# Will this change to a Trainium2 kernel pass its check?

The kernel runs 3 model parts in a row (gte, moonl, ernie) on the 8 cores of one Trainium2 chip. It is written with Tile and Bass and kept as a source tree under src/, which a build step joins into one file. The check builds it, runs it in the instruction-level simulator with the race detector on, and compares the outputs with a reference. The source before the change passes.

## The change

~~~diff
--- a/src/common/arena.py
+++ b/src/common/arena.py
@@ -3,16 +3,16 @@
 from src.common.base import BF, F32, P, nbytes
 BANK = 2048
 ZONES = {
-    "const": 11264,
+    "const": 12288,
     "early": 44608,
     "late": 17920,
     "mid": 43136,
     "cache": 33792,
     "act_a": 14080,
-    "act_b": 23040,
+    "act_b": 22016,
 }
 RINGS = {
-    "soft_p": (1280, 3), "soft_t": (1280, 3), "soft_stat": (32, 6), "ln_sq": (1024, 2), "ln_stat": (32, 4),
+    "soft_p": (1280, 3), "soft_t": (1280, 3), "soft_stat": (32, 6), "ln_sq": (1024, 2), "ln_stat": (64, 4),
     "rsqrt": (32, 4), "rope_t": (1536, 2), "rows32": (2048, 3), "rows16": (1024, 2), "ffn_act": (1024, 2), "moonl_kr": (256, 2),
 }
 def room(shape, dtype):
--- a/src/common/attend.py
+++ b/src/common/attend.py
@@ -1,6 +1,7 @@
 from dataclasses import dataclass
 from typing import Any
 from src.common.base import ACTF, ALU, AXIS, BF, F32, P
+from src.common.warm import warm
 @dataclass
 class Tile:
     q: Any
@@ -17,6 +18,8 @@
     pieces = 2 if t.n > 512 else 1
     w = t.n // pieces
     ps = k.arena.banks(t.kind, [P, 2 if t.kind == "pair" else 1, 512], F32)
+    if t.kind == "pair":
+        warm(k, ps[:, 0, :], 1)
     for i in range(pieces):
         k.pe.matmul(ps[0 : t.rows, i, 0:w], lhsT=t.q, rhs=t.kT[:, i * w : (i + 1) * w], start=True, stop=t.diagonal is None)
     if t.diagonal is not None:
--- a/src/common/consts.py
+++ b/src/common/consts.py
@@ -61,6 +61,7 @@
         self.s, self.not_s = self.parity[:, 0:1], self.parity[:, 1:2]
         self.minus_half = arena.sb("minus_half", [P, 1], F32, zone="const")
         self.ones = arena.sb("ones", [1, P], zone="const")
+        self.zeros = arena.sb("zeros", [P, 512], zone="const")
         self.first = (tile[:, 0 : 2 * P], shared[:, 0 : 2 * P])
         self.rest = [(tile[:, 2 * P :], shared[:, 2 * P :]), (ftile[:], f[:, :])]
         self.core = lambda pid: (ptile[:], per[ds(pid * P, P), :])
@@ -70,6 +71,7 @@
         k.dve.tensor_copy(self.s, bits[:])
         k.dve.tensor_scalar(out=self.not_s, in0=self.s, scalar1=-1.0, scalar2=1.0, op0=ALU.mult, op1=ALU.add)
     def fill(self, k):
+        k.dve.memset(self.zeros[:], 0.0)
         k.pool.memset(self.minus_half[:], -0.5)
         k.pool.memset(self.ones[:], 1.0)
 
--- a/src/common/ffn.py
+++ b/src/common/ffn.py
@@ -1,4 +1,5 @@
 from src.common.base import ALU, BF, F32, P
+from src.common.warm import warm
 def gated_down(k, name, wgu, wd, sizes, chunks, xT, f, func, dim, source):
     a, n, nb = k.arena, 8 * f, f // 16
     zone = f"act_{name[-1]}"
@@ -6,6 +7,8 @@
     at = 0
     for m, size in enumerate(sizes):
         ps = a.banks("pair", [P, 2, 512], F32)
+        if m == 0:
+            warm(k, ps[:, 0, :], 6)
         for i in range(2):
             view = ps[0:size, i, 0:n].rearrange("p (r t) -> p r t", r=8)
             for c in range(chunks):
--- a/src/common/norms.py
+++ b/src/common/norms.py
@@ -8,21 +8,22 @@
     k.pool.tensor_tensor(out=root, in0=var, in1=k.c.minus_half[0:rows, :], op=ALU.pow)
     return root
 def layer_norm(k, fold, ps, dim, eps, out):
-    a, n, w = k.arena, fold.rows, fold.width
-    x = a.ring("rows32", [P, 384], F32)[0:n, 0:w]
-    st = a.ring("ln_stat", [P, 3], F32)
-    total, neg, square = (st[0:n, i : i + 1] for i in range(3))
-    k.dve.tensor_scalar(out=x, in0=ps[0:n, 0:w], scalar1=1.0, scalar2=0.0, op0=ALU.mult, op1=ALU.add, accum_out=total)
+    a, n, w, count = k.arena, fold.rows, fold.width, fold.groups
+    st = a.ring("ln_stat", [P, 12], F32)
+    col = lambda i: st[0:n, i : i + 1]
+    k.dve.bn_stats(out=st[0:n, 0:6], in_=ps[0:n, 0:w])
+    k.dve.bn_aggr(out=st[0:n, 6:8], in_=st[0:n, 0:6])
     yield
-    sums = token_sums(k, fold, total)
-    k.dve.tensor_scalar(out=neg, in0=sums[0:n, :], scalar1=-1.0 / dim, scalar2=None, op0=ALU.mult)
-    sq = a.ring("ln_sq", [P, 512], BF)
-    k.act.activation(out=sq[0:n, 0:w], in_=x, func=ACTF.Square, bias=neg, accum_out=square)
+    sums = token_sums(k, fold, st[0:n, 6:8])
+    mean, off, square = col(8), col(9), col(10)
+    k.dve.tensor_scalar(out=mean, in0=sums[0:n, 0:1], scalar1=1.0 / count, scalar2=None, op0=ALU.mult)
+    k.dve.tensor_tensor(out=off, in0=col(6), in1=mean, op=ALU.subtract)
+    k.dve.scalar_tensor_tensor(out=square, in0=off, scalar=off, in1=col(7), op0=ALU.mult, op1=ALU.add)
     yield
     sums = token_sums(k, fold, square)
-    rstd = rsqrt(k, sums[0:n, :], 1.0 / dim, eps)
+    rstd = rsqrt(k, sums[0:n, :], 1.0 / count, eps)
     yield
-    k.dve.tensor_scalar(out=out, in0=x, scalar1=neg, scalar2=rstd, op0=ALU.add, op1=ALU.mult)
+    k.dve.tensor_scalar(out=out, in0=ps[0:n, 0:w], scalar1=mean, scalar2=rstd, op0=ALU.subtract, op1=ALU.mult)
 def rms_norm(k, fold, x, dim, eps, out):
     n, w = fold.rows, fold.width
     sq = k.arena.ring("ln_sq", [P, 512], BF)
--- a/src/common/out.py
+++ b/src/common/out.py
@@ -12,5 +12,5 @@
             for j in range(fold.groups):
                 lo = fold.stride * j + 16 * i + first
                 dst = out[row : row + 8 * m, fold.cols(j)].rearrange("(r a) c -> r a c", a=m)
-                k.stream.load(out=dst, in_=buf[:, lo : lo + m, :])
+                k.sp.dma_start(out=dst, in_=buf[:, lo : lo + m, :])
 
--- /dev/null
+++ b/src/common/warm.py
@@ -0,0 +1,5 @@
+from src.common.base import P
+def warm(k, ps, n):
+    for _ in range(n):
+        k.pe.matmul(ps[:, 0:512], lhsT=k.c.zeros[:, 0:P], rhs=k.c.zeros[:], start=True, stop=True)
+
--- a/src/gte/load.py
+++ b/src/gte/load.py
@@ -1,29 +1,32 @@
 from types import SimpleNamespace
-from src.common.base import ACTF, P
+from src.common.base import ACTF, P, ds
 from src.gte.config import HIDDEN, KC
 def begin(k):
-    a, sp, ins, c = k.arena, k.sp, k.ins, k.c
+    a, sp, pool, ins, c = k.arena, k.sp, k.pool, k.ins, k.c
     g = k.g = SimpleNamespace()
     g.x = a.sb("gte_x", [P, 5, 768], zone="early")
-    g.w3 = a.sb("gte_w3", [P, 3, KC, 192], zone="early")
+    g.w = a.sb("gte_w", [P, 3, KC, P], zone="early")
     g.brow = a.sb("gte_brow", [1, 3, 192], zone="early")
     g.cs = a.sb("gte_cs", [P, 2, 5, 32], zone="early")
     k.act.preload_act_table(ACTF.Exp)
-    sp.dma_start(out=c.first[0], in_=c.first[1])
+    k.act.dma_start(out=c.pid[:], in_=k.nc.partition_id_tensor[0:1, 0:1].broadcast_to([P, 1]))
     w = {n: ins[f"gte_w_{n}"][:, :].rearrange("(c p) n -> p c n", p=P) for n in "kqv"}
     x = ins["gte_x"][P:640, :].rearrange("(b p) n -> p b n", p=P)
+    shared = lambda i: sp.dma_start(out=g.w[:, i, :, 64:128], in_=w["kqv"[i]][:, :, 64:128])
+    sp.dma_start(out=c.first[0], in_=c.first[1])
     sp.dma_start(out=g.x[:, 0, :], in_=x[:, 0, :])
     sp.dma_start(out=g.x[:, 1:3, :], in_=x[:, 1:3, :])
-    sp.dma_start(out=g.w3[:, 0], in_=w["k"])
+    shared(0)
     sp.dma_start(out=g.x[:, 3, :], in_=x[:, 3, :])
     sp.dma_start(out=g.x[:, 4, :], in_=ins["gte_x"][0:P, :])
-    for i, n in ((1, "q"), (2, "v")):
-        sp.dma_start(out=g.w3[:, i], in_=w[n])
-    k.act.dma_start(out=c.pid[:], in_=k.nc.partition_id_tensor[0:1, 0:1].broadcast_to([P, 1]))
+    shared(1)
+    shared(2)
     for i, n in enumerate(("cos", "sin")):
-        k.act.dma_start(out=g.cs[:, i], in_=ins[f"gte_{n}"][:, :].rearrange("(b p) e -> p b e", p=P))
+        pool.dma_start(out=g.cs[:, i], in_=ins[f"gte_{n}"][:, :].rearrange("(b p) e -> p b e", p=P))
+    parity = pool.partition_id() % 2
     for i, n in enumerate("kqv"):
-        k.act.dma_start(out=g.brow[0:1, i, :], in_=ins[f"gte_b_{n}"][:].unsqueeze(0))
+        pool.dma_start(out=g.w[:, i, :, 0:64], in_=w[n][:, :, ds(parity * P, 64)])
+        pool.dma_start(out=g.brow[0:1, i, :], in_=ins[f"gte_b_{n}"][:].unsqueeze(0))
 def weights(k):
     a, ins, g, load = k.arena, k.ins, k.g, k.stream
     g.wo = a.sb("gte_wo", [P, 8, 768], zone="early")
@@ -43,7 +46,7 @@
 def release(k, stage):
     a = k.arena
     if stage == "attention":
-        a.free(*(f"gte_{n}" for n in ("xT", "w3", "brow", "cs", "cosT", "sinT", "kT", "qT", "qsh", "v", "bias", "bv")))
+        a.free(*(f"gte_{n}" for n in ("xT", "w", "brow", "cs", "cosT", "sinT", "kT", "qT", "qsh", "v", "bias", "bv")))
         a.drop_ring("gte_raw")
     elif stage == "mix":
         a.free("gte_x", "gte_wo")
--- a/src/gte/qkv.py
+++ b/src/gte/qkv.py
@@ -1,6 +1,7 @@
 from src.common.base import ACTF, ALU, BF, F32, P
 from src.common.consts import runs
 from src.common.rope import rotate
+from src.common.warm import warm
 from src.gte.config import KC
 def transpose_block(k, b):
     g = k.g
@@ -10,11 +11,6 @@
     cols = slice(b * P, (b + 1) * P)
     k.dve.tensor_copy(g.xT[:, 0:3, cols], pt[:, 0:3, :])
     k.act.copy(g.xT[:, 3:6, cols], pt[:, 3:6, :])
-def own_head(k, i):
-    g, c = k.g, k.c
-    own = g.w3[:, i, :, 0:64]
-    k.dve.tensor_scalar(out=own, in0=own, scalar1=c.not_s, scalar2=None, op0=ALU.mult)
-    k.dve.scalar_tensor_tensor(out=own, in0=g.w3[:, i, :, 128:192], scalar=c.s, in1=own, op0=ALU.mult, op1=ALU.add)
 def table(k, i, t):
     pt = k.arena.banks("one", [P, 5, P], BF)
     for b in range(5):
@@ -30,13 +26,18 @@
             col = slice(2 * j + i, 2 * j + i + 1)
             k.pe.matmul(ps[0:64, col], lhsT=g.brow[0:1, i, lo : lo + 64], rhs=c.ident[0:1, 0:1], start=True, stop=True)
             k.pe.matmul(ps[64:128, col], lhsT=g.brow[0:1, i, 64:128], rhs=c.ident[0:1, 0:1], start=True, stop=True)
-    k.dve.tensor_scalar(out=g.bias[:, 2:4], in0=ps[:, 0:2], scalar1=c.not_s, scalar2=None, op0=ALU.mult)
-    k.dve.scalar_tensor_tensor(out=g.bias[:, 0:2], in0=ps[:, 2:4], scalar=c.s, in1=g.bias[:, 2:4], op0=ALU.mult, op1=ALU.add)
-    k.dve.tensor_scalar(out=g.bias[:, 1:2], in0=g.bias[:, 1:2], scalar1=0.125, scalar2=None, op0=ALU.mult)
+    both = k.arena.ring("rsqrt", [P, 4], F32)
+    k.act.copy(both[:], ps[:])
+    pool = k.pool
+    pool.tensor_scalar(out=both[:, 0:2], in0=both[:, 0:2], scalar1=c.not_s, scalar2=None, op0=ALU.mult)
+    pool.tensor_scalar(out=both[:, 2:4], in0=both[:, 2:4], scalar1=c.s, scalar2=None, op0=ALU.mult)
+    pool.tensor_tensor(out=g.bias[:, 0:2], in0=both[:, 0:2], in1=both[:, 2:4], op=ALU.add)
+    pool.tensor_scalar(out=g.bias[:, 1:2], in0=g.bias[:, 1:2], scalar1=0.125, scalar2=None, op0=ALU.mult)
     row = g.brow[0:1, 2, :]
-    k.dve.tensor_scalar(out=g.bv[0:1, 64:128], in0=row[:, 0:64], scalar1=c.not_s[0:1], scalar2=None, op0=ALU.mult)
-    k.dve.scalar_tensor_tensor(out=g.bv[0:1, 0:64], in0=row[:, 128:192], scalar=c.s[0:1], in1=g.bv[0:1, 64:128], op0=ALU.mult, op1=ALU.add)
-    k.dve.tensor_copy(g.bv[0:1, 64:128], row[:, 64:128])
+    pool.tensor_scalar(out=row[:, 0:64], in0=row[:, 0:64], scalar1=c.not_s[0:1], scalar2=None, op0=ALU.mult)
+    pool.tensor_scalar(out=row[:, 128:192], in0=row[:, 128:192], scalar1=c.s[0:1], scalar2=None, op0=ALU.mult)
+    pool.tensor_tensor(out=g.bv[0:1, 0:64], in0=row[:, 0:64], in1=row[:, 128:192], op=ALU.add)
+    pool.tensor_copy(g.bv[0:1, 64:128], row[:, 64:128])
 def pieces(out, half):
     if half:
         return [(out[:, 320:640], slice(0, 320))]
@@ -53,17 +54,18 @@
     def product(i, h):
         ps = a.banks("pair", [P, 320], F32)
         for kc in range(KC):
-            k.pe.matmul(ps[:], lhsT=g.w3[:, i, kc, 0:P], rhs=g.xT[:, kc, 320 * h : 320 * h + 320], start=kc == 0, stop=kc == KC - 1)
+            k.pe.matmul(ps[:], lhsT=g.w[:, i, kc, :], rhs=g.xT[:, kc, 320 * h : 320 * h + 320], start=kc == 0, stop=kc == KC - 1)
         raws[i, h] = a.ring("gte_raw", [P, 320])
         k.act.activation(out=raws[i, h][:], in_=ps[:], func=ACTF.Identity, bias=g.bias[:, i : i + 1], scale=(1.0, 0.125)[i])
     def turned(i, h):
         out, cols = (g.kT, g.qT)[i], slice(320 * h, 320 * h + 320)
         rotate(k, pieces(out, h) if i else [(out[:, cols], slice(0, 320))], raws[i, h][:], g.cos[:, cols], g.sin[:, cols], c.swap_gte)
+    warm(k, a.banks("pair", [P, 512], F32), 8)
     transpose_block(k, 0)
     table(k, 0, g.cos)
+    warm(k, a.banks("pair", [P, 512], F32), 3)
     transpose_block(k, 1)
     biases(k)
-    own_head(k, 0)
     transpose_block(k, 2)
     table(k, 1, g.sin)
     product(0, 0)
@@ -71,16 +73,14 @@
     transpose_block(k, 4)
     turned(0, 0)
     product(0, 1)
-    own_head(k, 1)
     product(1, 0)
     turned(0, 1)
     product(1, 1)
-    own_head(k, 2)
     turned(1, 0)
     for b in range(5):
         ps = a.banks("one", [P, P], F32)
         for kc in range(KC):
-            k.pe.matmul(ps[:], lhsT=g.xT[:, kc, b * P : (b + 1) * P], rhs=g.w3[:, 2, kc, 0:P], start=kc == 0, stop=False)
+            k.pe.matmul(ps[:], lhsT=g.xT[:, kc, b * P : (b + 1) * P], rhs=g.w[:, 2, kc, :], start=kc == 0, stop=False)
         k.pe.matmul(ps[:], lhsT=c.ones[0:1, :], rhs=g.bv[0:1, :], start=False, stop=True)
         k.act.copy(g.v[:, b, :], ps[:])
         if b == 0:
--- a/src/schedule.py
+++ b/src/schedule.py
@@ -22,15 +22,17 @@
 from src.moonl.config import CHUNKS as MOONL_CHUNKS
 A, B = CHUNKS
 MA, MB = MOONL_CHUNKS
-def together(*gens):
+def together(*gens, steps=None):
     results, live = [None] * len(gens), dict(enumerate(gens))
     while live:
         for i, gen in list(live.items()):
-            try:
-                next(gen)
-            except StopIteration as stop:
-                results[i] = stop.value
-                del live[i]
+            for _ in range(steps[i] if steps else 1):
+                try:
+                    next(gen)
+                except StopIteration as stop:
+                    results[i] = stop.value
+                    del live[i]
+                    break
     return results
 def finish(gen):
     return together(gen)[0]
@@ -97,42 +99,38 @@
         return (yield from attend(k, "moonl_a", rows_out, tiles, 1))
     mixed_a, sums_b = together(chain_a(), ffn_b)
     gte_load.release(k, "ffn")
-    bufs = [rows.send(k, "gte_a", A.fold, y_a)]
-    keys = ernie_keys.prepare(k)
-    some(keys, 6)
-    (mx_a, mh_a), y_b, _ = together(moonl_mix.chunk(k, MA, mixed_a, A.fold, y_a), gte_ffn.finish(k, B, x_b, sums_b), keys)
+    finish(ernie_keys.prepare(k))
+    (mx_a, mh_a), y_b = together(moonl_mix.chunk(k, MA, mixed_a, A.fold, y_a), gte_ffn.finish(k, B, x_b, sums_b))
     gte_load.release(k, "norms")
     full_b = finish(moonl_pre.chunk(k, MB, B.fold, y_b))
     sums_a = finish(moonl_ffn.chunk(k, MA, mh_a))
-    bufs.append(rows.send(k, "gte_b", B.fold, y_b))
+    bufs = [rows.send(k, f"gte_{ch.name}", ch.fold, y) for ch, y in ((A, y_a), (B, y_b))]
     finish(moonl_qkv.chunk(k, MB, full_b))
     moonl_load.release(k, "qkv")
     rows_b, tiles_b = moonl_attention.chunk(k, MB)
-    some(tiles_b, 1)
+    some(tiles_b, 2)
     y1_a = moonl_ffn.finish(k, MA, mx_a, sums_a)
     ernie_qkv.gather_rows(k, y1_a)
     some(tiles_b, 2)
+    for ch, buf in zip(CHUNKS, bufs):
+        rows.store(k, ch.fold, buf, ch.blocks, lambda b: ROWS[b], k.outs[0])
+    project = ernie_qkv.project(k)
+    mixed_b, _ = together(attend(k, "moonl_b", rows_b, tiles_b, 3), project)
+    moonl_load.release(k, "attention")
+    buf_a = rows.send(k, "moonl_a", MA.fold, y1_a)
+    rows.store(k, MA.fold, buf_a, MA.blocks, lambda b: 128 * b, k.outs[1])
+    attention = ernie_attention.run(k)
+    some(attention, 2)
+    mx_b, mh_b = finish(moonl_mix.chunk(k, MB, mixed_b, B.fold, y_b))
     def tail():
-        yield from ernie_qkv.project(k)
-        yield from ernie_attention.run(k)
+        yield from attention
         yield from ernie_mix.project(k)
         yield from ernie_ffn.run(k)
     def chain_b():
-        mixed = yield from attend(k, "moonl_b", rows_b, tiles_b, 3)
-        moonl_load.release(k, "attention")
-        yield
-        yield
-        mx, mh = yield from moonl_mix.chunk(k, MB, mixed, B.fold, y_b, late=True)
-        yield
-        yield
-        sums = yield from moonl_ffn.chunk(k, MB, mh, late=True)
-        y = moonl_ffn.finish(k, MB, mx, sums)
-        return y, rows.send(k, "moonl_b", MB.fold, y)
-    buf_a = rows.send(k, "moonl_a", MA.fold, y1_a)
-    _, (y1_b, buf_b) = together(tail(), chain_b())
+        sums = yield from moonl_ffn.chunk(k, MB, mh_b, late=True)
+        y = moonl_ffn.finish(k, MB, mx_b, sums)
+        return rows.send(k, "moonl_b", MB.fold, y)
+    _, buf_b = together(tail(), chain_b(), steps=(1, 2))
     ernie_ffn.total(k)
-    for ch, buf in zip(CHUNKS, bufs):
-        rows.store(k, ch.fold, buf, ch.blocks, lambda b: ROWS[b], k.outs[0])
-    for ch, buf in zip(MOONL_CHUNKS, (buf_a, buf_b)):
-        rows.store(k, ch.fold, buf, ch.blocks, lambda b: 128 * b, k.outs[1])
+    rows.store(k, MB.fold, buf_b, MB.blocks, lambda b: 128 * b, k.outs[1])
 
~~~

## Review

The diff shrinks zone act_b from 23040 to 22016 bytes and grows const from 11264 to 12288 for a new zeros tile, while warm matmuls, ring widths and the schedule order also change. Which tiles are placed with a zone argument, and which of them land in act_a, act_b or const?

~~~text
$ grep -rnE 'zone|a\.free\(|arena\.free\(|drop_ring' src
src/gte/mix.py:10:        t = k.g.mixT[ch.name] = k.arena.sb(f"mixT_{ch.name}", [P, 8, ch.fold.stride], zone="const")
src/gte/mix.py:15:    full = a.sb(f"gte_x1T_all_{ch.name}", [P, 8, KC * f], zone=f"act_{ch.name}")
src/gte/mix.py:28:    own = a.sb(f"gte_x1T_{ch.name}", [P, KC, f], zone="act_a")
src/gte/attention.py:5:    send = a.sb(f"gte_mix_{ch.name}", [P, len(ch.blocks), P], zone=f"act_{ch.name}")
src/gte/ffn.py:11:        t = g.gain[ch.name] = a.sb(f"gte_gain_{ch.name}", [P, 2, fold.width], zone="late")
src/gte/ffn.py:21:    recv = a.sb(f"gte_sums_{ch.name}", [P, nb * D], zone=f"act_{ch.name}")
src/gte/ffn.py:26:    a.free(f"gte_{ch.name}_part")
src/gte/ffn.py:38:    y = a.sb(f"gte_y_{ch.name}", [P, w], zone=f"act_{ch.name}")
src/gte/ffn.py:41:    a.free(f"gte_x1T_{ch.name}", f"gte_sums_{ch.name}")
src/gte/load.py:7:    g.x = a.sb("gte_x", [P, 5, 768], zone="early")
src/gte/load.py:8:    g.w3 = a.sb("gte_w3", [P, 3, KC, 192], zone="early")
src/gte/load.py:9:    g.brow = a.sb("gte_brow", [1, 3, 192], zone="early")
src/gte/load.py:10:    g.cs = a.sb("gte_cs", [P, 2, 5, 32], zone="early")
src/gte/load.py:29:    g.wo = a.sb("gte_wo", [P, 8, 768], zone="early")
src/gte/load.py:35:    g.wgu = a.sb("gte_wgu", [P, 2, KC, HIDDEN], zone="late")
src/gte/load.py:38:    g.wd = a.sb("gte_wd", [P, 3, 768], zone="late")
src/gte/load.py:40:    g.grow = a.sb("gte_grow", [2, 768], zone="late")
src/gte/load.py:46:        a.free(*(f"gte_{n}" for n in ("xT", "w3", "brow", "cs", "cosT", "sinT", "kT", "qT", "qsh", "v", "bias", "bv")))
src/gte/load.py:47:        a.drop_ring("gte_raw")
src/gte/load.py:49:        a.free("gte_x", "gte_wo")
src/gte/load.py:51:        a.free("gte_wgu", "gte_wd")
src/gte/load.py:53:        a.free("gte_grow", "gte_gain_a", "gte_gain_b")
src/gte/qkv.py:26:    g.bias, g.bv = a.sb("gte_bias", [P, 4], F32, zone="early"), a.sb("gte_bv", [1, P], zone="early")
src/gte/qkv.py:47:    g.xT = a.sb("gte_xT", [P, KC, 640], zone="early")
src/gte/qkv.py:48:    g.cos, g.sin = a.sb("gte_cosT", [P, 640], zone="early"), a.sb("gte_sinT", [P, 640], zone="early")
src/gte/qkv.py:49:    g.kT, g.qT, g.v = a.sb("gte_kT", [P, 640], zone="early"), a.sb("gte_qT", [P, 640], zone="early"), a.sb("gte_v", [P, 5, P], zone="act_b")
src/gte/qkv.py:91:    g.qsh = a.sb("gte_qsh", [P, 320], zone="act_b")
src/ernie/mix.py:29:    a.free("ernie_heads", "ernie_terms", "ernie_mine")
src/ernie/ffn.py:7:    every = a.sb("ernie_every", [P, 8, 256], zone="act_a")
src/ernie/load.py:7:    e.cs, e.cs_k = a.sb("ernie_cs", [P, 2, 64], zone="const"), a.sb("ernie_cs_k", [P, 2, 16], zone="const")
src/ernie/load.py:15:    e.kn = k.arena.sb("ernie_kn", [P, UNITS, NB, P], zone="cache")
src/ernie/load.py:21:    e.vn = k.arena.sb("ernie_vn", [P, UNITS, NB, P], zone="cache")
src/ernie/load.py:27:    e.wqkv, e.wo = a.sb("ernie_wqkv", [P, 8, 320], zone="early"), a.sb("ernie_wo", [P, 2, 1024], zone="early")
src/ernie/load.py:33:    e.wgu = a.sb("ernie_wgu", [P, 2, 8, HIDDEN], zone="early")
src/ernie/load.py:36:    e.wd = a.sb("ernie_wd", [P, 3, 1024], zone="early")
src/ernie/qkv.py:36:    a.free("ernie_hT", "ernie_mine", "ernie_turn")
src/ernie/qkv.py:39:    a.free("ernie_rows")
src/ernie/qkv.py:65:    a.free("ernie_wide")
src/ernie/keys.py:6:    e.kT = a.sb("ernie_kT", [P, UNITS, KEYS + 2], zone="early")
src/ernie/keys.py:18:    a.free("ernie_kn")
(96 lines in all)
~~~

The grep listed many of the zoned tiles: gte_v, gte_qsh, the gte_mix, gte_x1T_all, gte_sums and gte_y tiles of chunk b go to act_b, and gte_x1T goes to act_a. It cut at 39 of 96 lines, so moonl and src/common are not shown. Following ZONES in the diff, how does src/common/arena.py place, reuse, release and overflow a zone, a bank and a ring?

~~~text
$ cat -n src/common/arena.py | sed -n '1,80p'
1	from math import prod
2	import concourse.bass as bass
3	from src.common.base import BF, F32, P, nbytes
4	BANK = 2048
5	ZONES = {
6	    "const": 11264,
7	    "early": 44608,
8	    "late": 17920,
9	    "mid": 43136,
10	    "cache": 33792,
11	    "act_a": 14080,
12	    "act_b": 23040,
13	}
14	RINGS = {
15	    "soft_p": (1280, 3), "soft_t": (1280, 3), "soft_stat": (32, 6), "ln_sq": (1024, 2), "ln_stat": (32, 4),
16	    "rsqrt": (32, 4), "rope_t": (1536, 2), "rows32": (2048, 3), "rows16": (1024, 2), "ffn_act": (1024, 2), "moonl_kr": (256, 2),
17	}
18	def room(shape, dtype):
19	    return -(-prod(shape[1:]) * nbytes(dtype) // 32) * 32
20	class Arena:
21	    def __init__(self, tc, stack):
22	        self.sbuf = stack.enter_context(tc.tile_pool(name="sb", bufs=1))
23	        self.turns = stack.enter_context(tc.tile_pool(name="turns", bufs=1))
24	        self.psum = stack.enter_context(tc.tile_pool(name="ps", bufs=1, space=bass.MemoryType.PSUM))
25	        self.zones, at = {}, 0
26	        for name, size in ZONES.items():
27	            self.zones[name] = (at, at + size)
28	            at += size
29	        self.live, self.freed, self.count, self.rings = {}, [], 0, {}
30	    def _fit(self, name, size, zone):
31	        at, end = self.zones[zone]
32	        spots = []
33	        for lo, hi in sorted(v for v in self.live.values() if v[1] > at and v[0] < end) + [(end, end)]:
34	            if lo - at >= size:
35	                spots += [(at, lo - at), (lo - size, lo - at)]
36	            at = max(at, hi)
37	        assert spots, f"zone {zone} has no {size} bytes for {name}: {sorted((v, n) for n, v in self.live.items() if self.zones[zone][0] <= v[0] < end)}"
38	        age = lambda lo: max([i for i, (a, b) in enumerate(self.freed) if a < lo + size and b > lo], default=-1)
39	        return min(spots, key=lambda s: (max(0, age(s[0]) - len(self.freed) + 4), s[1], s[0]))[0]
40	    def sb(self, name, shape, dtype=BF, zone="act_a"):
41	        assert name not in self.live, name
42	        size = room(shape, dtype)
43	        lo = self._fit(name, size, zone)
44	        self.live[name] = (lo, lo + size)
45	        self.count += 1
46	        return self.sbuf.tile([P, *shape[1:]], dtype, name=f"{name}_{self.count}", tag=f"{name}_{self.count}", offset=lo)
47	    def free(self, *names):
48	        for name in names:
49	            self.freed.append(self.live.pop(name))
50	    def open_ring(self, name, size, n, zone="act_a"):
51	        lo = self._fit(name, size * n, zone)
52	        self.live[name], self.rings[name] = (lo, lo + size * n), [lo, size, n, 0]
53	    def drop_ring(self, *names):
54	        self.free(*names)
55	        for name in names:
56	            del self.rings[name]
57	    def ring(self, name, shape, dtype=BF):
58	        self.count += 1
59	        tag = f"{name}_{self.count}"
60	        if name in RINGS:
61	            size, n = RINGS[name]
62	            assert room(shape, dtype) <= size, name
63	            return self.turns.tile([P, *shape[1:]], dtype, name=tag, tag=name, bufs=n)
64	        lo, size, n, i = self.rings[name]
65	        assert room(shape, dtype) <= size, name
66	        self.rings[name][3] += 1
67	        return self.sbuf.tile([P, *shape[1:]], dtype, name=tag, tag=tag, offset=lo + size * (i % n))
68	    def banks(self, kind, shape, dtype=F32):
69	        n, bufs = {"pair": (2, 2), "one": (1, 4)}[kind]
70	        assert prod(shape[1:]) * nbytes(dtype) <= BANK * n, shape
71	        self.count += 1
72	        return self.psum.tile([P, *shape[1:]], dtype, name=f"{kind}_{self.count}", tag=kind, bufs=bufs)
~~~

The arena puts zoned tiles at fixed offsets, asserts when a zone is full, and gives pair two slots of two banks and one four slots of one bank. The changed layer_norm reads ps last, after two token_sums, where the old one copied it to rows32 first. What do token_sums, rsqrt and layer_norm allocate, and where do their yields lie?

~~~text
$ cat -n src/common/norms.py | sed -n '1,60p'
1	from src.common.base import ACTF, ALU, BF, F32, P
2	from src.common.fold import token_sums
3	def rsqrt(k, mean, scale, eps):
4	    rows = mean.shape[0]
5	    st = k.arena.ring("rsqrt", [P, 2], F32)
6	    var, root = st[0:rows, 0:1], st[0:rows, 1:2]
7	    k.dve.tensor_scalar(out=var, in0=mean, scalar1=scale, scalar2=eps, op0=ALU.mult, op1=ALU.add)
8	    k.pool.tensor_tensor(out=root, in0=var, in1=k.c.minus_half[0:rows, :], op=ALU.pow)
9	    return root
10	def layer_norm(k, fold, ps, dim, eps, out):
11	    a, n, w = k.arena, fold.rows, fold.width
12	    x = a.ring("rows32", [P, 384], F32)[0:n, 0:w]
13	    st = a.ring("ln_stat", [P, 3], F32)
14	    total, neg, square = (st[0:n, i : i + 1] for i in range(3))
15	    k.dve.tensor_scalar(out=x, in0=ps[0:n, 0:w], scalar1=1.0, scalar2=0.0, op0=ALU.mult, op1=ALU.add, accum_out=total)
16	    yield
17	    sums = token_sums(k, fold, total)
18	    k.dve.tensor_scalar(out=neg, in0=sums[0:n, :], scalar1=-1.0 / dim, scalar2=None, op0=ALU.mult)
19	    sq = a.ring("ln_sq", [P, 512], BF)
20	    k.act.activation(out=sq[0:n, 0:w], in_=x, func=ACTF.Square, bias=neg, accum_out=square)
21	    yield
22	    sums = token_sums(k, fold, square)
23	    rstd = rsqrt(k, sums[0:n, :], 1.0 / dim, eps)
24	    yield
25	    k.dve.tensor_scalar(out=out, in0=x, scalar1=neg, scalar2=rstd, op0=ALU.add, op1=ALU.mult)
26	def rms_norm(k, fold, x, dim, eps, out):
27	    n, w = fold.rows, fold.width
28	    sq = k.arena.ring("ln_sq", [P, 512], BF)
29	    square = k.arena.ring("ln_stat", [P, 1], F32)
30	    k.act.activation(out=sq[0:n, 0:w], in_=x, func=ACTF.Square, accum_out=square[0:n, :])
31	    yield
32	    sums = token_sums(k, fold, square[0:n, :])
33	    rstd = rsqrt(k, sums[0:n, :], 1.0 / dim, eps)
34	    yield
35	    k.dve.tensor_scalar(out=out, in0=x, scalar1=rstd, scalar2=None, op0=ALU.mult)
~~~

The arena lines show no release of a bank or of a RINGS slot. The changed layer_norm keeps its PSUM tile through three yields, so callers and other takers of pair or one slots matter. Which lines call layer_norm and which lines take banks, pair or one?

~~~text
$ grep -rnE 'banks\(|layer_norm\(|token_sums\(' src
src/gte/mix.py:20:    ps = a.banks("one", [P, w], F32)
src/gte/mix.py:25:    yield from layer_norm(k, fold, ps, D, EPS, n16[0:n, 0:w])
src/gte/ffn.py:13:            ps = a.banks("one", [P, fold.width], F32)
src/gte/ffn.py:37:    yield from layer_norm(k, fold, ps, D, EPS, x)
src/gte/qkv.py:7:    pt = k.arena.banks("one", [P, KC, P], BF)
src/gte/qkv.py:19:    pt = k.arena.banks("one", [P, 5, P], BF)
src/gte/qkv.py:27:    ps = a.banks("one", [P, 4], F32)
src/gte/qkv.py:54:        ps = a.banks("pair", [P, 320], F32)
src/gte/qkv.py:81:        ps = a.banks("one", [P, P], F32)
src/ernie/mix.py:16:    ps = a.banks("one", [P, 256], F32)
src/ernie/mix.py:22:    ps = a.banks("one", [P, 256], F32)
src/ernie/attention.py:9:    g.s = (k.arena.banks("pair", [P, 1024], F32), k.arena.banks("one", [P, 512], F32))
src/ernie/attention.py:30:        pt = k.arena.banks("one", [P, hi - lo, P], BF)
src/ernie/attention.py:36:    out = a.banks("one", [P, P], F32)
src/ernie/attention.py:44:    pt = a.banks("one", [P, P], BF)
src/ernie/ffn.py:11:        t = a.banks("one", [P, P], F32)
src/ernie/ffn.py:20:    pt = a.banks("one", [P, 96], BF)
src/ernie/ffn.py:25:    y = a.banks("one", [P, 256], F32)
src/ernie/ffn.py:33:    total = a.banks("one", [P, 256], F32)
src/ernie/qkv.py:23:    ps = a.banks("one", [P, 320], F32)
src/ernie/qkv.py:43:    pt = a.banks("one", [P, 2, TOKENS], BF)
src/ernie/qkv.py:55:    kps = a.banks("one", [P, 6], F32)
src/ernie/qkv.py:60:        ps = a.banks("one", [P, P], F32)
src/ernie/keys.py:11:            pt = a.banks("one", [P, n, P], BF)
src/moonl/mix.py:24:    ps = a.banks("one", [P, w], F32)
src/moonl/pre.py:13:    ps = a.banks("one", [P, 1], F32)
src/moonl/pre.py:24:    ps = a.banks("one", [P, 288], F32)
src/moonl/pre.py:57:    pt = a.banks("one", [P, 3, T], BF)
src/moonl/tables.py:10:        pt = a.banks("one", [P, 4, P], wide.dtype)
src/moonl/tables.py:19:        ps = a.banks("one", [P, 32], F32)
src/moonl/qkv.py:18:        ps = a.banks("one", [P, n], F32)
src/moonl/qkv.py:24:    ps = a.banks("pair", [P, HEADS, 512], F32)
src/moonl/qkv.py:35:        ps = a.banks("one", [P, HEADS, 64], F32)
src/common/arena.py:68:    def banks(self, kind, shape, dtype=F32):
src/common/gains.py:12:    pt = k.arena.banks("one", [P, total], BF)
src/common/rope.py:6:    ps = k.arena.banks("one", [P, cols], F32)
src/common/fold.py:29:    pt = k.arena.banks("one", [P, fold.blocks, P], BF)
src/common/fold.py:35:def token_sums(k, fold, stats):
src/common/fold.py:37:    ps = k.arena.banks("one", [P, n], F32)
src/common/ffn.py:8:        ps = a.banks("pair", [P, 2, 512], F32)
(50 lines in all)
~~~

norms.py lines 10-25 show the old code copied ps before its first yield, and each token_sums takes a one bank at fold.py line 37. gte/ffn.py line 37 and gte/mix.py line 25 appear as callers holding a one bank. What is ps at gte/ffn.py line 37, who writes it, and when are the act tiles freed?

~~~text
$ cat -n src/gte/ffn.py | sed -n '1,45p'
1	from src.common.base import ACTF, ALU, F32, P
2	from src.common.exchange import Exchange
3	from src.common.ffn import gated_down, reduce_rows
4	from src.common.norms import layer_norm
5	from src.gte.config import CHUNKS, D, EPS, KC
6	def gains(k):
7	    a, g = k.arena, k.g
8	    g.gain = {}
9	    for ch in CHUNKS:
10	        fold = ch.fold
11	        t = g.gain[ch.name] = a.sb(f"gte_gain_{ch.name}", [P, 2, fold.width], zone="late")
12	        for i in range(2):
13	            ps = a.banks("one", [P, fold.width], F32)
14	            one = k.c.ident[0:2, i : i + 1].broadcast_to([2, fold.stride])
15	            for j in range(fold.groups):
16	                k.pe.matmul(ps[fold.part(j), :], lhsT=one, rhs=g.grow[0:2, fold.cols(j)], start=True, stop=True)
17	            k.act.copy(t[0 : fold.rows, i, :], ps[0 : fold.rows, :])
18	def chunk(k, ch, full, late=False):
19	    a, g = k.arena, k.g
20	    f, nb = ch.tokens, len(ch.blocks)
21	    recv = a.sb(f"gte_sums_{ch.name}", [P, nb * D], zone=f"act_{ch.name}")
22	    there = Exchange(k, recv[:], ch.name, late)
23	    xT = full[:].rearrange("p r (c t) -> p r c t", c=KC)
24	    part = yield from gated_down(k, f"gte_{ch.name}", g.wgu, g.wd, (P, P, P), KC, lambda c: xT[:, :, c, :], f, ACTF.Gelu_apprx_tanh, D, f"gte_x1T_all_{ch.name}")
25	    there.scatter_rows(part[:].rearrange("p b n -> p (b n)"))
26	    a.free(f"gte_{ch.name}_part")
27	    return recv
28	def finish(k, ch, own, recv):
29	    a, g = k.arena, k.g
30	    fold, n, w = ch.fold, ch.fold.rows, ch.fold.width
31	    ps = reduce_rows(k, fold, recv, len(ch.blocks), D, last=False)
32	    for j in range(fold.groups):
33	        for h in range(fold.blocks):
34	            k.pe.matmul(ps[fold.part(j, ch.tokens), h * P : (h + 1) * P], lhsT=own[:, fold.blocks * j + h, :], rhs=k.c.ident,
35	                        start=False, stop=h == fold.blocks - 1)
36	    x = a.ring("rows32", [P, 384], F32)[0:n, 0:w]
37	    yield from layer_norm(k, fold, ps, D, EPS, x)
38	    y = a.sb(f"gte_y_{ch.name}", [P, w], zone=f"act_{ch.name}")
39	    k.dve.tensor_tensor(out=x, in0=x, in1=g.gain[ch.name][0:n, 0, :], op=ALU.mult)
40	    k.dve.tensor_tensor(out=y[0:n, :], in0=x, in1=g.gain[ch.name][0:n, 1, :], op=ALU.add)
41	    a.free(f"gte_x1T_{ch.name}", f"gte_sums_{ch.name}")
42	    return y
~~~

gte/ffn.py lines 31-37 show ps comes from reduce_rows, gets identity matmuls and then goes through layer_norm; line 41 frees gte_x1T and gte_sums after y is placed. The writers inside reduce_rows are not shown there. From its import on line 3, which banks do reduce_rows and gated_down take in common/ffn.py, and with which zone does gated_down place its tiles?

~~~text
$ cat -n src/common/ffn.py | sed -n '1,60p'
1	from src.common.base import ALU, BF, F32, P
2	def gated_down(k, name, wgu, wd, sizes, chunks, xT, f, func, dim, source):
3	    a, n, nb = k.arena, 8 * f, f // 16
4	    zone = f"act_{name[-1]}"
5	    hid = a.sb(f"{name}_hid", [P, len(sizes), nb, P], zone=zone)
6	    at = 0
7	    for m, size in enumerate(sizes):
8	        ps = a.banks("pair", [P, 2, 512], F32)
9	        for i in range(2):
10	            view = ps[0:size, i, 0:n].rearrange("p (r t) -> p r t", r=8)
11	            for c in range(chunks):
12	                k.pe.matmul(view, lhsT=wgu[:, i, c, at : at + size], rhs=xT(c), start=c == 0, stop=c == chunks - 1)
13	                if c == chunks // 2 - 1:
14	                    yield
15	            if i == 0:
16	                act = a.ring("ffn_act", [P, 512])
17	                k.act.activation(out=act[0:size, 0:n], in_=ps[0:size, 0, 0:n], func=func)
18	            yield
19	        out = hid[0:size, m].rearrange("p i (r a) -> p r i a", r=8)
20	        pair = [x[0:size, 0:n].rearrange("p (r i a) -> p r i a", r=8, a=16) for x in (act, ps[:, 1])]
21	        k.dve.tensor_tensor(out=out, in0=pair[0], in1=pair[1], op=ALU.mult)
22	        at += size
23	    a.free(source)
24	    part, half = a.sb(f"{name}_part", [P, nb, dim], zone=zone), dim // 2
25	    for i in range(nb):
26	        ps = a.banks("pair", [P, 2, 512], F32)
27	        for h in range(2):
28	            for m, size in enumerate(sizes):
29	                k.pe.matmul(ps[:, h, 0:half], lhsT=hid[0:size, m, i, :], rhs=wd[0:size, m, h * half : (h + 1) * half],
30	                            start=m == 0, stop=m == len(sizes) - 1)
31	        k.act.copy(part[:, i, 0:half], ps[:, 0, 0:half])
32	        k.dve.tensor_copy(part[:, i, half:dim], ps[:, 1, 0:half])
33	        yield
34	    a.free(f"{name}_hid")
35	    return part
36	def reduce_rows(k, fold, recv, blocks, dim, last=True):
37	    ps = k.arena.banks("one", [P, fold.width], F32)
38	    m = fold.stride
39	    for i in range(blocks):
40	        lhsT = k.c.sumw[:, 64 - 16 * i : 64 - 16 * i + m]
41	        for j in range(fold.groups):
42	            at = i * dim + fold.width * j
43	            k.pe.matmul(ps[fold.part(j), :], lhsT=lhsT, rhs=recv[:, at : at + fold.width], start=i == 0, stop=last and i == blocks - 1)
44	    return ps
~~~

common/ffn.py lines 3-5 and 24 put hid and part into the act zone named by the chunk letter; line 37 takes a one bank for ps. The diff moves rows.send of gte_a behind moonl_mix.chunk and moonl_ffn.chunk of MA, so hid may be placed before y_a is sent. Does moonl/mix.py free the y that it is passed, and what does it do with late?

~~~text
$ cat -n src/moonl/mix.py | sed -n '1,50p'
1	from src.common import heads
2	from src.common.base import ALU, F32, P
3	from src.common.exchange import Exchange
4	from src.common.fold import by_chunk, linear_steps, transposed
5	from src.common.norms import rms_norm
6	from src.moonl.config import D, EPS
7	def residual(k, fold, ps, old, y):
8	    for j in range(fold.groups):
9	        at = 0
10	        while at < fold.width:
11	            src, col = divmod((fold.width * j + at) % 768, old.width)
12	            n = min(fold.width - at, old.width - col, 768 - (fold.width * j + at) % 768)
13	            lhsT = k.c.ident[0 : old.rows, old.part(src)]
14	            k.pe.matmul(ps[fold.part(j), at : at + n], lhsT=lhsT, rhs=y[0 : old.rows, col : col + n], start=False, stop=at + n == fold.width)
15	            at += n
16	def chunk(k, ch, recv, old, y, late=False):
17	    a, m, T = k.arena, k.m, ch.tokens
18	    fold, w = ch.fold, ch.fold.width
19	    full = a.sb(f"moonl_hT_all_{ch.name}", [P, 8, 8 * T], zone=f"act_{ch.name}")
20	    there = Exchange(k, full[:], ch.name, late)
21	    mixT = k.g.mixT[ch.name]
22	    heads.turn(k, f"moonl_{ch.name}", recv, mixT)
23	    yield
24	    ps = a.banks("one", [P, w], F32)
25	    yield from linear_steps(k, fold, ps, [(mixT[:, r, :], lambda j, r=r: m.wo[:, r, fold.cols(j)]) for r in range(8)], last=False)
26	    residual(k, fold, ps, old, y)
27	    x = a.sb(f"moonl_x_{ch.name}", [P, w], F32, zone=f"act_{ch.name}")
28	    k.dve.tensor_copy(x[:], ps[:])
29	    h = a.ring("rows16", [P, w])
30	    yield from rms_norm(k, fold, x[:], D, EPS, h[:])
31	    pt = by_chunk(fold, transposed(k, fold, h), T)
32	    yield
33	    send = a.sb(f"moonl_hT_{ch.name}", [P, 8, T], zone=f"act_{ch.name}")
34	    gain = k.gain["moonl_g_m"].rearrange("p (j h) -> p j h", j=fold.groups).unsqueeze(3).broadcast_to([P, fold.groups, fold.blocks, T])
35	    k.dve.tensor_tensor(out=send[:].rearrange("p (j h) t -> p j h t", j=fold.groups), in0=pt, in1=gain, op=ALU.mult)
36	    there.gather(send[:].rearrange("p c t -> p (c t)"))
37	    a.free(f"moonl_hT_{ch.name}", f"gte_y_{ch.name}")
38	    return x, full
~~~

moonl/mix.py line 37 does free gte_y_a, and line 20 hands late to Exchange. In the diff rows.send of y_a runs after that free and after moonl_ffn.chunk of MA, so y_a may be overwritten at its old offset. Which tiles of src/moonl, with what shapes, zones and frees, lie in act_a then, and what are the chunk sizes?

~~~text
$ grep -rnE '\.sb\(|free\(|open_ring\(|gated_down\(|^[A-Z_, ]+ = |Chunk\(|Fold\(' src/moonl
src/moonl/mix.py:19:    full = a.sb(f"moonl_hT_all_{ch.name}", [P, 8, 8 * T], zone=f"act_{ch.name}")
src/moonl/mix.py:27:    x = a.sb(f"moonl_x_{ch.name}", [P, w], F32, zone=f"act_{ch.name}")
src/moonl/mix.py:33:    send = a.sb(f"moonl_hT_{ch.name}", [P, 8, T], zone=f"act_{ch.name}")
src/moonl/mix.py:37:    a.free(f"moonl_hT_{ch.name}", f"gte_y_{ch.name}")
src/moonl/pre.py:46:        t = k.m.pre[ch.name] = k.arena.sb(f"moonl_pre_{ch.name}", [P, NC, ch.tokens], zone="const")
src/moonl/pre.py:50:    full = a.sb(f"moonl_full_{ch.name}", [P, 8, NC * T], zone=f"act_{ch.name}")
src/moonl/config.py:3:D, KC, EPS = 1024, 6, 1e-6
src/moonl/config.py:4:SCALE = 0.132680694
src/moonl/config.py:5:HEADS = 2
src/moonl/config.py:6:HIDDEN = 352
src/moonl/config.py:7:SIZES = (128, 128, 96)
src/moonl/config.py:8:NC = 9
src/moonl/config.py:20:CHUNKS = (Chunk("a", (0,), Fold(4, 32, 256)), Chunk("b", (1, 2, 3), Fold(2, 64, 512)))
src/moonl/config.py:21:EIGHT = ("core_a", "core_b", "hbm")
src/moonl/config.py:22:SPEC = {
src/moonl/tables.py:6:    wide = a.sb("moonl_cs_wide", [P, 4, 2, 2, 16])
src/moonl/tables.py:27:    a.free("moonl_cs_wide", "moonl_cs")
src/moonl/attention.py:6:    send = a.sb(f"moonl_mix_{ch.name}", [P, len(ch.blocks), P], zone=f"act_{ch.name}")
src/moonl/ffn.py:7:    recv = a.sb(f"moonl_sums_{ch.name}", [P, len(ch.blocks) * D], zone=f"act_{ch.name}")
src/moonl/ffn.py:10:    part = yield from gated_down(k, f"moonl_{ch.name}", m.wgu, m.wd, SIZES, 8, lambda c: xT[:, :, c, :], ch.tokens, ACTF.Silu, D, f"moonl_hT_all_{ch.name}")
src/moonl/ffn.py:12:    a.free(f"moonl_{ch.name}_part")
src/moonl/ffn.py:17:    y = a.sb(f"moonl_y_{ch.name}", [P, ch.fold.width], zone=f"act_{ch.name}")
src/moonl/ffn.py:19:    a.free(f"moonl_x_{ch.name}", f"moonl_sums_{ch.name}")
src/moonl/load.py:7:    m.cs = a.sb("moonl_cs", [P, 4, 32])
src/moonl/load.py:12:    m.wkv_raw, m.wq_raw = a.sb("moonl_wkv_raw", [P, 8, 288], zone="act_b"), a.sb("moonl_wq_raw", [P, 8, 192], zone="act_b")
src/moonl/load.py:13:    m.lift = a.sb("moonl_lift", [P, 2, 256], zone="mid")
src/moonl/load.py:14:    m.cos, m.sin = a.sb("moonl_cosT", [P, 512], zone="mid"), a.sb("moonl_sinT", [P, 512], zone="mid")
src/moonl/load.py:15:    m.own = {ch.name: a.sb(f"moonl_own_{ch.name}", [ch.tokens, 4, 16], F32, zone="mid") for ch in CHUNKS}
src/moonl/load.py:20:    m.wo = a.sb("moonl_wo", [P, 8, 1024], zone="mid")
src/moonl/load.py:22:    m.wgu = a.sb("moonl_wgu", [P, 2, 8, HIDDEN], zone="mid")
src/moonl/load.py:25:    m.wd = a.sb("moonl_wd", [P, 3, 1024], zone="mid")
src/moonl/load.py:32:    m.wkv, m.wq = a.sb("moonl_wkv", [P, KC, 288], zone="mid"), a.sb("moonl_wq", [P, KC, 192], zone="mid")
src/moonl/load.py:42:    a.free("moonl_wkv_raw", "moonl_wq_raw")
src/moonl/load.py:45:        k.arena.free("moonl_wkv", "moonl_wq", "moonl_lift", "moonl_cosT", "moonl_sinT", "moonl_own_a", "moonl_own_b")
src/moonl/load.py:47:        k.arena.free("moonl_qT", "moonl_kT", "moonl_v")
src/moonl/load.py:49:        k.arena.free("moonl_wo")
src/moonl/qkv.py:6:    m.qT, m.kT = a.sb("moonl_qT", [P, HEADS, 512]), a.sb("moonl_kT", [P, HEADS, 512])
src/moonl/qkv.py:7:    m.v = a.sb("moonl_v", [P, 4, P])
src/moonl/qkv.py:14:    lat = a.sb(f"moonl_latT_{ch.name}", [P, 2, n], zone=f"act_{ch.name}")
src/moonl/qkv.py:40:    a.free(f"moonl_full_{ch.name}", f"moonl_latT_{ch.name}")
~~~

The grep showed act_a holds moonl_hT_all_a, moonl_x_a, moonl_sums_a, and by default moonl_qT, moonl_kT and moonl_v; chunk a has one block and width 256, so the sums tile takes 1024 x 2 = 2048 bytes. Whether one covers gte_y_a is not shown. If a tile is placed over y_a before rows.send reads it, what do the libraries do with the old tile (raise, wait, or let it read)?

~~~text
$ grep -rnE 'overlap|released|stale|offset: *(int|Optional)|use.after|uninit|TileRelease' lib/concourse/tile.py
(library or docs, not printed)
~~~

The grep pointed to lib/concourse/tile.py, lines 78, 596, 751, 2147-2149 and 2724, but those do not show what becomes of an old tile read after its bytes are reused; that stays open. The layout of act_a decides whether reuse happens. In src/schedule.py, named by the diff, what comes before and after gte_y_a is freed?

~~~text
$ cat -n src/schedule.py | sed -n '60,138p'
60	def run(k):
61	    with k.tc.manual_schedule():
62	        body(k)
63	def body(k):
64	    k.c.fill(k)
65	    loads(k)
66	    gte_mix.operands(k)
67	    moonl_pre.operands(k)
68	    k.c.find_parity(k)
69	    gte_qkv.project(k)
70	    rows_a, tiles_a = gte_attention.chunk(k, A)
71	    mixed_a = finish(attend(k, "gte_a", rows_a, tiles_a, 1))
72	    rows_b, tiles_b = gte_attention.chunk(k, B)
73	    some(tiles_b, 3)
74	    gains.columns(k)
75	    (x_a, full_a), mixed_b = together(gte_mix.chunk(k, A, mixed_a, late=True), attend(k, "gte_b", rows_b, tiles_b, 4))
76	    gte_load.release(k, "attention")
77	    gte_ffn.gains(k)
78	    moonl_load.prepare(k)
79	    moonl_tables.build(k)
80	    sums_a = finish(gte_ffn.chunk(k, A, full_a))
81	    x_b, full_b = finish(gte_mix.chunk(k, B, mixed_b))
82	    gte_load.release(k, "mix")
83	    ernie_load.attention_weights(k)
84	    ernie_load.ffn_weights(k)
85	    y_a = finish(gte_ffn.finish(k, A, x_a, sums_a))
86	    ffn_b = gte_ffn.chunk(k, B, full_b, late=True)
87	    pre_a = moonl_pre.chunk(k, MA, A.fold, y_a)
88	    some(pre_a, 4)
89	    ernie_keys.operands(k)
90	    moonl_qkv.begin(k)
91	    def chain_a():
92	        full = yield from pre_a
93	        yield
94	        yield
95	        yield from moonl_qkv.chunk(k, MA, full)
96	        rows_out, tiles = moonl_attention.chunk(k, MA)
97	        return (yield from attend(k, "moonl_a", rows_out, tiles, 1))
98	    mixed_a, sums_b = together(chain_a(), ffn_b)
99	    gte_load.release(k, "ffn")
100	    bufs = [rows.send(k, "gte_a", A.fold, y_a)]
101	    keys = ernie_keys.prepare(k)
102	    some(keys, 6)
103	    (mx_a, mh_a), y_b, _ = together(moonl_mix.chunk(k, MA, mixed_a, A.fold, y_a), gte_ffn.finish(k, B, x_b, sums_b), keys)
104	    gte_load.release(k, "norms")
105	    full_b = finish(moonl_pre.chunk(k, MB, B.fold, y_b))
106	    sums_a = finish(moonl_ffn.chunk(k, MA, mh_a))
107	    bufs.append(rows.send(k, "gte_b", B.fold, y_b))
108	    finish(moonl_qkv.chunk(k, MB, full_b))
109	    moonl_load.release(k, "qkv")
110	    rows_b, tiles_b = moonl_attention.chunk(k, MB)
111	    some(tiles_b, 1)
112	    y1_a = moonl_ffn.finish(k, MA, mx_a, sums_a)
113	    ernie_qkv.gather_rows(k, y1_a)
114	    some(tiles_b, 2)
115	    def tail():
116	        yield from ernie_qkv.project(k)
117	        yield from ernie_attention.run(k)
118	        yield from ernie_mix.project(k)
119	        yield from ernie_ffn.run(k)
120	    def chain_b():
121	        mixed = yield from attend(k, "moonl_b", rows_b, tiles_b, 3)
122	        moonl_load.release(k, "attention")
123	        yield
124	        yield
125	        mx, mh = yield from moonl_mix.chunk(k, MB, mixed, B.fold, y_b, late=True)
126	        yield
127	        yield
128	        sums = yield from moonl_ffn.chunk(k, MB, mh, late=True)
129	        y = moonl_ffn.finish(k, MB, mx, sums)
130	        return y, rows.send(k, "moonl_b", MB.fold, y)
131	    buf_a = rows.send(k, "moonl_a", MA.fold, y1_a)
132	    _, (y1_b, buf_b) = together(tail(), chain_b())
133	    ernie_ffn.total(k)
134	    for ch, buf in zip(CHUNKS, bufs):
135	        rows.store(k, ch.fold, buf, ch.blocks, lambda b: ROWS[b], k.outs[0])
136	    for ch, buf in zip(MOONL_CHUNKS, (buf_a, buf_b)):
137	        rows.store(k, ch.fold, buf, ch.blocks, lambda b: 128 * b, k.outs[1])
~~~

src/schedule.py lines 100-107 show the old send of y_a stood ahead of moonl_mix.chunk for MA; in the diff it stands behind both the free and moonl_ffn.chunk for MA. Overlap in act_a stays open. Lines 43 and 46 of the arena give tiles offsets inside one pool. What does the tile pool do with a tile of given offset when an older tile holds the bytes and is used afterwards?

~~~text
$ grep -rnE 'offset=|offset:|overlap|deadlock|after (it was |its )?release|no longer|alias|evict|reuse' docs
(library or docs, not printed)
~~~

The grep pointed to docs/trainium-docs/programming-models/02-tile.md, lines 29 and 48-50: tiles placed by hand may overlap, and Tile makes a tile's first write wait for earlier tiles on the bytes. What it says of a use of the older tile after that write is cut off. What do those lines and the ones beside them say of it: a refusal, a cycle of waits, or a read of other data?

~~~text
$ cat -n docs/trainium-docs/programming-models/02-tile.md | sed -n '44,80p'
(library or docs, not printed)
~~~

The page says that the first write of a tile placed by hand waits for the last use of tiles written earlier on its bytes. So the first write of a tile placed over y_a would likely wait for a late read of y_a. The exact offsets, rows.send, fold.py and warm's slots were not read and stay open. Does the changed kernel build and pass?

## Verdict

1. The change moves rows.send of y_a from schedule.py line 100 to behind moonl_mix.chunk and moonl_ffn.chunk of MA. It also shrinks act_b by 1024 bytes, lets layer_norm keep its PSUM tile, and adds warm matmuls.
2. Before, y_a was sent ahead of moonl_mix.chunk, whose line 37 frees gte_y_a. The arena could then reuse the bytes, since the last read was already issued.
3. Now line 37 frees gte_y_a while a read is still to come. arena.py lines 47-49 do not check that. moonl_ffn.chunk then places moonl_sums_a (2048 bytes), moonl_a_hid (common/ffn.py lines 4-5) and moonl_a_part in act_a. One likely covers y_a; the offsets were not worked out, so the overlap is weighed as open.
4. The Tile page says the first write of the covering tile waits for the last use of y_a. run uses manual_schedule (line 61), and that use is now written after moonl_ffn.chunk. Its engine was not read; it likely stands behind work that needs the covering tile, which closes a cycle.
5. layer_norm: ps at gte/ffn.py line 31 is one of four one slots and is now held through two token_sums; interleaved takers were not all read, so this is open. The act_b fit and warm's slots are open too, and weighed lower.
6. The heaviest risk is step 4: a cycle of waits, found by the build.

Forecast: deadlock.

## The check

~~~text
tile_stack_gte_moonl_ernie.py: 37 modules, 1488 lines
E   concourse.bass_interp.DeadlockException: Deadlock detected!
E   Tile moonl_a_hid_293_1469 (needed by I-1495, InstTensorTensor from src/common/ffn.py:24) is waiting for a slot of tag 'moonl_a_hid_293' (without tag= or offset=, a tile's tag is its name) of pool 'sb' (bufs=1); live tiles on the bytes of that tag's free slots: gte_y_a_188_982.
E   Tile pair_298_1516 (needed by I-1517, InstMatmult from src/common/ffn.py:15) is waiting for a slot of tag 'pair' of pool 'ps' (bufs=2); all of that tag's slots are held by pair_294_1470, pair_296_1496.
E   If the tiles on a line above must be live at the same time, raise bufs= for their tag or give some of them another tag.
E   If tiles on the same bytes must be live at the same time, give one of them other bytes, for example with offset= or a larger ring window.
Core 0 deadlocked waiting for tile slot moonl_a_hid_293_1469 (space=SB, bytes=98304, tag=Some("moonl_a_hid_293_sb_95")) in I-1495
Core 0 deadlocked waiting for tile slot pair_298_1516 (space=PSUM, bytes=524288, tag=Some("pair_ps_101")) in I-1517
(cores stuck: [0]; every core's waits and its program are in check.log)
1 failed
~~~

## Finding the cause

The output answers the question: the build stops, and moonl_a_hid waits for a slot whose bytes gte_y_a still holds. The overlap open before is thus shown, and the second line is a pair slot stalled by it. From the diff's rows.send, which module sends y_a, with which buffers and engines? It is likely in src/common/out.py.

~~~text
$ cat -n src/common/out.py | sed -n '1,30p'
1	from src.common.base import BF
2	from src.common.consts import runs
3	from src.common.exchange import Exchange
4	def send(k, name, fold, y):
5	    buf = k.nc.dram_tensor(f"{name}_rows", [8, fold.rows, fold.width], BF, addr_space="Shared")
6	    Exchange(k, buf[:, :, :], name).gather_dram(y[0 : fold.rows, :])
7	    return buf
8	def store(k, fold, buf, blocks, first_row, out):
9	    for i, block in enumerate(blocks):
10	        for first, m, base, step in runs(block):
11	            row = first_row(block) + base
12	            for j in range(fold.groups):
13	                lo = fold.stride * j + 16 * i + first
14	                dst = out[row : row + 8 * m, fold.cols(j)].rearrange("(r a) c -> r a c", a=m)
15	                k.sp.dma_start(out=dst, in_=buf[:, lo : lo + m, :])
~~~

out.py lines 4-7 show send makes a dram_tensor buffer and an Exchange whose gather_dram reads y, so it places no tile. These lines name no engine for the send. In src/common/exchange.py, imported on line 3, how does gather_dram send y_a, and how is each Exchange opened?

~~~text
$ cat -n src/common/exchange.py | sed -n '1,80p'
1	from contextlib import ExitStack
2	from src.common.base import GROUPS
3	class Exchange:
4	    def __init__(self, k, out, stream, late=False):
5	        self.k, self.out, self.stream, self.stack = k, out, stream, ExitStack()
6	        late or self._open()
7	    def _open(self):
8	        self.cc = self.stack.enter_context(self.k.tc.collective(replica_groups=GROUPS, shared_outs=[self.out], sems=1, stream=self.stream))
9	    def _send(self, pairs, **pattern):
10	        hasattr(self, "cc") or self._open()
11	        (recv,) = self.cc.sems
12	        inc = sum(self.cc.remote_dma_broadcast_einops(out, in_, remote_sem=recv, **pattern) for out, in_ in pairs)
13	        self.cc.wait_inc(recv, inc, acquire=[self.out])
14	        self.stack.close()
15	    def gather_rows(self, pairs):
16	        self._send(pairs, repeat="R p f -> S (R p) f")
17	    def scatter_columns(self, in_):
18	        self._send([(self.out, in_)], rearrange="R p S f -> S p R f")
19	    def gather(self, in_):
20	        self._send([(self.out, in_)], repeat="R p f -> S p R f")
21	    def gather_dram(self, in_):
22	        self._send([(self.out, in_)], repeat="R p f -> S R p f")
23	    def scatter_rows(self, in_):
24	        self._send([(self.out, in_)], rearrange="R (S a) f -> S (R a) f")
~~~

The deadlock message names gte_y_a, moonl_a_hid and pair slots, so the line order of the changed src/schedule.py decides. Which lines of that file now send, store, mix and run the MA and MB feed-forward parts?

~~~text
$ grep -rnE 'rows\.(send|store)|moonl_mix\.chunk|moonl_ffn\.|gte_ffn\.finish|ernie_keys\.prepare|gte_load\.release' src/schedule.py
78:    gte_load.release(k, "attention")
84:    gte_load.release(k, "mix")
87:    y_a = finish(gte_ffn.finish(k, A, x_a, sums_a))
101:    gte_load.release(k, "ffn")
102:    finish(ernie_keys.prepare(k))
103:    (mx_a, mh_a), y_b = together(moonl_mix.chunk(k, MA, mixed_a, A.fold, y_a), gte_ffn.finish(k, B, x_b, sums_b))
104:    gte_load.release(k, "norms")
106:    sums_a = finish(moonl_ffn.chunk(k, MA, mh_a))
107:    bufs = [rows.send(k, f"gte_{ch.name}", ch.fold, y) for ch, y in ((A, y_a), (B, y_b))]
112:    y1_a = moonl_ffn.finish(k, MA, mx_a, sums_a)
116:        rows.store(k, ch.fold, buf, ch.blocks, lambda b: ROWS[b], k.outs[0])
120:    buf_a = rows.send(k, "moonl_a", MA.fold, y1_a)
121:    rows.store(k, MA.fold, buf_a, MA.blocks, lambda b: 128 * b, k.outs[1])
124:    mx_b, mh_b = finish(moonl_mix.chunk(k, MB, mixed_b, B.fold, y_b))
130:        sums = yield from moonl_ffn.chunk(k, MB, mh_b, late=True)
131:        y = moonl_ffn.finish(k, MB, mx_b, sums)
132:        return rows.send(k, "moonl_b", MB.fold, y)
135:    rows.store(k, MB.fold, buf_b, MB.blocks, lambda b: 128 * b, k.outs[1])
~~~

exchange.py lines 9-14 and 21-22 show gather_dram sends from its input through a collective broadcast and places no tile; lines 4-8 open each Exchange on a named stream. The grep put the send of both gte results at schedule.py line 107, behind line 106. Does sending y_a ahead of line 102, with y_b left at line 107, let the build finish and the outputs match?

The message names moonl_a_hid waiting for bytes that gte_y_a still holds. schedule.py line 103 runs moonl_mix.chunk for MA, whose line 37 frees gte_y_a in the arena. Line 106 then runs moonl_ffn.chunk for MA, where common/ffn.py places moonl_a_hid in act_a on those bytes. Its multiply must wait for the last use of y_a, which is the send on line 107, issued after that chunk. In the manual order the chunk must get on first: the multiply waits for the slot, pair_294 and pair_296 stay held, and the next pair matmul stalls too. The line that set it off is the new bufs list on line 107, which moved the send of y_a from ahead of moonl_mix.chunk to behind moonl_ffn.chunk.

~~~diff
--- a/src/schedule.py
+++ b/src/schedule.py
@@ -99,12 +99,13 @@
         return (yield from attend(k, "moonl_a", rows_out, tiles, 1))
     mixed_a, sums_b = together(chain_a(), ffn_b)
     gte_load.release(k, "ffn")
+    bufs = [rows.send(k, "gte_a", A.fold, y_a)]
     finish(ernie_keys.prepare(k))
     (mx_a, mh_a), y_b = together(moonl_mix.chunk(k, MA, mixed_a, A.fold, y_a), gte_ffn.finish(k, B, x_b, sums_b))
     gte_load.release(k, "norms")
     full_b = finish(moonl_pre.chunk(k, MB, B.fold, y_b))
     sums_a = finish(moonl_ffn.chunk(k, MA, mh_a))
-    bufs = [rows.send(k, f"gte_{ch.name}", ch.fold, y) for ch, y in ((A, y_a), (B, y_b))]
+    bufs.append(rows.send(k, "gte_b", B.fold, y_b))
     finish(moonl_qkv.chunk(k, MB, full_b))
     moonl_load.release(k, "qkv")
     rows_b, tiles_b = moonl_attention.chunk(k, MB)
~~~

The build should get past moonl_a_hid, since the send of y_a is issued before the arena frees its bytes. gte_y_b is freed later, by the mix of MB, so its send stays in time. The check likely passes on all 8 cores; a second stall from the other changes is less likely.

~~~text
tile_stack_gte_moonl_ernie.py: 37 modules, 1489 lines
Relative error of output 0 in the simulator: 4.521e-03
Relative error of output 1 in the simulator: 7.814e-03
Relative error of output 2 in the simulator: 9.405e-03
1 passed
~~~

The fix was run again with one part left out at a time (lines of the changed kernel):
- src/schedule.py:102: needed; without it: E   NameError: name 'bufs' is not defined
- src/schedule.py:107: needed; without it: E   ValueError: Tensor name 'gte_a_rows' already used (TensorDebugInfo(tensor_name='gte_a_rows', format='NHC', shape=VecI64([8, 96, 256])))

## Why

In the changed src/schedule.py, line 103 runs moonl_mix.chunk for MA, which frees gte_y_a in the arena; line 106 runs moonl_ffn.chunk, whose gated_down places moonl_a_hid in act_a; line 107 sends y_a only afterwards. The build deadlocked: moonl_a_hid waited for bytes on which gte_y_a was live, and pair_298 waited while pair_294 and pair_296 held both pair slots. Moving only the send of y_a ahead of line 102 made the check pass, with the rest of the change in place. The runs do not isolate which engine's order kept the send behind the chunk; the two left-out runs ended in Python errors. In these runs, sending y_a ahead of the mix that frees gte_y_a held, and sending it behind moonl_ffn.chunk, which placed moonl_a_hid on those bytes, failed.

Read before the verdict: src/common/arena.py:1-80, src/common/norms.py:1-60, src/gte/ffn.py:1-45, src/common/ffn.py:1-60, src/moonl/mix.py:1-50, src/schedule.py:60-138, docs/trainium-docs/programming-models/02-tile.md:44-80.
